# Will this change to a Trainium2 kernel pass its check?

The kernel runs 3 model parts in a row (gptneo, yuan, nllbd) on the 8 cores of one Trainium2 chip. It is written with Tile and Bass and kept as a source tree under src/, which a build step joins into one file. The check builds it, runs it in the instruction-level simulator with the race detector on, and compares the outputs with a reference. The source before the change passes.

## The change

~~~diff
--- a/src/common/arena.py
+++ b/src/common/arena.py
@@ -43,7 +43,7 @@
     "y_pb": (R8 + 13 * KB + 128, (128,), BF),
     "y_pt": (R8 + 13 * KB + 384, (4, 32), BF),
     "y_sq": (R8 + 14 * KB, (2048,), BF),
-    "y_mix": (R8 + 18 * KB, (2, 8, 2, 64), BF),
+    "y_mix": (R8 + 18 * KB, (8, 2, 2, 64), BF),
 }
 NLLBD = {
     "n_rows": (R1, (2, 1024), F32),
@@ -115,9 +115,9 @@
     **{f"n_dn{h}": (2 + h, (512,), F32) for h in range(2)},
     **{f"n_pt{h}": (4 + h, (3, 128), BF) for h in range(2)},
     "n_rowp": (6, (512,), F32),
-    "n_memp": (6, (8, 128), BF),
-    "n_memk": (6, (384,), F32),
-    "n_memv": (6, (3, 128), F32),
+    "n_memp": (7, (8, 128), BF),
+    "n_memk": (3, (384,), F32),
+    "n_memv": (7, (3, 128), F32),
     "n_y": (7, (128,), F32),
 }
 
--- a/src/nllbd/attend.py
+++ b/src/nllbd/attend.py
@@ -54,7 +54,7 @@
             x = pe.matmul(mem["n_mx"][hs, :], value(c)[:, hs], mem["n_pT"][:, h, c, :], start=c == 0, stop=c == BLOCKS[i] - 1)
     x.then_inc(sem["n_mix"], 1)
     act.wait_ge(sem["n_mix"], i + 1)
-    act.wait_ge(sem["sent"], 16 * (6, 8)[i])
+    act.wait_ge(sem["sent"], 16 * (5, 7)[i])
     act.copy(mem["n_mix_own"], mem["n_mx"]).then_inc(sem["n_mixe"], 1)
     pool.wait_ge(sem["n_mixe"], i + 1)
     gather(core, mem["n_mixes"], mem["n_mix_own"], ("n_mix_a", "n_mix_c")[i], "sent", "R p f -> S p R f")
--- a/src/nllbd/ffn.py
+++ b/src/nllbd/ffn.py
@@ -45,5 +45,5 @@
     gather(core, mem["y2"], mem["n_y2_own"], "n_y2_all", "sent", "R p f -> S p R f")
     dve.wait_ge(sem["n_y2_all"], ARRIVED)
     dve.wait_ge(sem["y_y1_all"], ARRIVED)
-    pool.wait_ge(sem["sent"], 192)
+    pool.wait_ge(sem["sent"], 176)
 
--- a/src/nllbd/norm.py
+++ b/src/nllbd/norm.py
@@ -1,7 +1,7 @@
 from src.common.exchange import ARRIVED, gather
 from src.common.types import ACT, ALU, F32
 from src.nllbd.plan import COL, SITES, WIDTH
-BEFORE = (4, 7, 9)
+BEFORE = (3, 6, 8)
 def send(core, i, x, x_bf):
     nc, mem, sem = core.nc, core.mem, core.sem
     pe, act, dve, pool = nc.tensor, nc.scalar, nc.vector, nc.gpsimd
--- a/src/nllbd/plan.py
+++ b/src/nllbd/plan.py
@@ -4,18 +4,21 @@
 SEMS += ["n_ht", "n_hid", "n_dn", "n_dna", "n_dnv", "n_y2", "n_y2e"]
 SITES = ("a", "c", "m")
 SLOTS = [f"n_pay_{s}" for s in SITES] + ["n_mix_a", "n_mix_c", "n_parts", "n_y2_all"]
-W_QKV, W_O, W_CQ, MEM, W_CK, W_CV, W_CO, W_UP, W_DOWN = 29, 32, 33, 34, 35, 36, 37, 38, 39
+MEM, W_CK, W_CV = 25, 26, 27
+W_QKV, W_CQ, W_O, W_CO, W_UP, W_DOWN = 32, 35, 36, 37, 38, 39
 WIDTH = {"a": 384, "c": 128, "m": 512}
 COL = {"a": 0, "c": 384, "m": 512}
 BIAS = {"a": "nllbd_b_q", "c": "nllbd_b_cq", "m": "nllbd_b_up"}
+def rows(core, n):
+    return core.ins["nllbd_w_" + n][:, :].rearrange("(r p) n -> p r n", p=128)
+def sources(core):
+    w = [(core.mem["n_w_" + n], rows(core, n), [("y_proj", 2)]) for n in ("ck", "cv")]
+    return [(core.mem["n_mem"], core.ins["nllbd_mem"][:, :].rearrange("(c p) d -> p c d", p=128), [("y_sc", 32)]), *w]
 def stream(core):
-    mem, ins = core.mem, core.ins
-    by_row = lambda n: ins["nllbd_" + n][:, :].rearrange("(r p) n -> p r n", p=128)
+    mem = core.mem
     after = lambda slot: [(slot, ARRIVED)]
-    loads = [(mem["n_w_qkv"][:, :, 128 * i : 128 * i + 128], by_row("w_" + n), [("y_proj", 2)]) for i, n in enumerate("qkv")]
-    loads += [(mem["n_w_" + n], by_row("w_" + n), after("n_pay_a")) for n in ("o", "cq")]
-    loads += [(mem["n_mem"], ins["nllbd_mem"][:, :].rearrange("(c p) d -> p c d", p=128), after("n_pay_a"))]
-    loads += [(mem["n_w_" + n], by_row("w_" + n), after("n_pay_a")) for n in ("ck", "cv")]
-    loads += [(mem["n_w_" + n], by_row("w_" + n), after("n_pay_c")) for n in ("co", "up")]
-    return loads + [(mem["n_w_down"], by_row("w_down"), after("n_pay_m"))]
+    loads = [(mem["n_w_qkv"][:, :, 128 * i : 128 * i + 128], rows(core, n), []) for i, n in enumerate("qkv")]
+    loads += [(mem["n_w_cq"], rows(core, "cq"), [])]
+    loads += [(mem["n_w_" + n], rows(core, n), after("n_pay_a")) for n in ("o", "co", "up")]
+    return loads + [(mem["n_w_down"], rows(core, "down"), after("n_pay_c"))]
 
--- a/src/nllbd/prepare.py
+++ b/src/nllbd/prepare.py
@@ -12,7 +12,7 @@
             pe.wait_ge(sem[RING_NAMES[load % RING]], 16 * (load // RING + 1))
     pe.wait_ge(sem["y_mix"], 2)
     pe.wait_ge(sem["n_rowe"], 2 * i + j)
-    pe.wait_ge(sem["n_meme"], (0, 3, 5)[i])
+    pe.wait_ge(sem["n_meme"], 5)
     at = first(ROWS, VECTORS[i][j])
     for r in range(8):
         vec = mem["vec_bf"][:, at + r : at + r + 1].to_broadcast([128, 128])
--- a/src/nllbd/sources.py
+++ b/src/nllbd/sources.py
@@ -5,7 +5,6 @@
     pe, dve, mem, sem = core.nc.tensor, core.nc.vector, core.mem, core.sem
     if c == 0:
         pe.wait_ge(sem[RING_NAMES[MEM % RING]], 16 * (MEM // RING + 1))
-        pe.wait_ge(sem["n_rowe"], 2)
     pe.wait_ge(sem["n_meme"], c)
     for r in range(8):
         x = pe.transpose(mem["n_memp"][:, r, :], mem["n_mem"][:, c, 128 * r : 128 * r + 128], mem["ident"])
@@ -16,7 +15,7 @@
     pe, dve, mem, sem = core.nc.tensor, core.nc.vector, core.mem, core.sem
     pe.wait_ge(sem[RING_NAMES[W_CK % RING]], 16 * (W_CK // RING + 1))
     pe.wait_ge(sem["n_meme"], 3)
-    pe.wait_ge(sem["n_rowe"], 4)
+    pe.wait_ge(sem["y_soft"], 20)
     for r in range(8):
         pe.matmul(mem["n_memk"], mem["n_w_ck"][:, r, :], mem["n_memT"][:, r].rearrange("p c t -> p (c t)"), start=r == 0, stop=False)
     at = first(WIDTHS, "nllbd_b_ck")
--- a/src/schedule.py
+++ b/src/schedule.py
@@ -13,7 +13,7 @@
     vectors.load(core)
     loads = gptneo.stream(core)
     stream.issue(core, loads, 0)
-    stream.issue(core, loads + yuan.stream(core, core.nc.sync.partition_id()) + nllbd.stream(core), len(loads))
+    stream.issue(core, loads + yuan.stream(core, core.nc.sync.partition_id(), nllbd.sources(core)) + nllbd.stream(core), len(loads))
     consts.build(core)
     pid = core.nc.gpsimd.partition_id()
     norm.run(core)
@@ -39,13 +39,17 @@
     softmax.run(core, 0)
     scores.cached(core, 1, range(32))
     values.run(core, 0, range(4))
-    values.send(core, 0)
+    values.close(core, 0)
     softmax.run(core, 1)
+    for c in range(3):
+        sources.flip(core, c)
+    sources.keys(core)
+    sources.values(core)
     values.run(core, 1, range(4))
-    values.send(core, 1)
-    output.part(core, 0)
+    values.close(core, 1)
+    values.send(core)
     prepare.row(core, 0, 0)
-    output.part(core, 1)
+    output.run(core)
     output.finish(core)
     decode(core)
 def decode(core):
@@ -56,23 +60,19 @@
     output.spread(core)
     attend.queries(core, 0)
     attend.run(core, 0)
-    for c in range(3):
-        sources.flip(core, c)
+    prepare.row(core, 1, 0)
+    prepare.row(core, 1, 1)
     residual.add(core, 0)
     norms.send(core, 1, mem["n_x"], mem["n_x_bf"])
     residual.keep(core, 0)
-    prepare.row(core, 1, 0)
-    prepare.row(core, 1, 1)
-    sources.keys(core)
+    prepare.row(core, 2, 0)
     norms.project(core, 1)
-    sources.values(core)
     attend.queries(core, 1)
     attend.run(core, 1)
-    prepare.row(core, 2, 0)
+    prepare.row(core, 2, 1)
     residual.add(core, 1)
     norms.send(core, 2, mem["n_x"], mem["n_x_bf"])
     residual.keep(core, 1)
-    prepare.row(core, 2, 1)
     norms.project(core, 2)
     ffn.run(core)
     ffn.reduce(core)
--- a/src/yuan/output.py
+++ b/src/yuan/output.py
@@ -9,19 +9,19 @@
     for c in range(2):
         i = pool.tensor_copy(mem["y0_res"][:, c, :], y0[:, bass.ds(pid * 128 + 1024 * c, 128)])
     i.then_inc(sem["y_res"], 1)
-def part(core, s):
+def run(core):
     pe, mem, sem = core.nc.tensor, core.mem, core.sem
     acc, mix, w = mem["y_y1"], mem["y_mix"], mem["y_w_o"]
-    if s == 0:
-        for i in (W_O, W_O + 1):
-            pe.wait_ge(sem[RING_NAMES[i % RING]], 16 * (i // RING + 1))
-        pe.wait_ge(sem["y_soft"], 20)
-        pe.wait_ge(sem["y_res"], 1)
-        pe.matmul(acc, mem["ident"], mem["y0_res"].rearrange("p c n -> p (c n)"), start=True, stop=False)
-    pe.wait_ge(sem[f"y_mix{s}"], ARRIVED)
-    for k in range(16):
-        i = pe.matmul(acc[64 * s : 64 * s + 64], mix[:, s, k // 2, k % 2, :], w[:, k].rearrange("p c n -> p (c n)"), start=False, stop=k == 15)
-    i.then_inc(sem["y_out"], 1)
+    for i in (W_O, W_O + 1):
+        pe.wait_ge(sem[RING_NAMES[i % RING]], 16 * (i // RING + 1))
+    pe.wait_ge(sem["y_soft"], 20)
+    pe.wait_ge(sem["y_res"], 1)
+    pe.matmul(acc, mem["ident"], mem["y0_res"].rearrange("p c n -> p (c n)"), start=True, stop=False)
+    pe.wait_ge(sem["y_mixes"], ARRIVED)
+    for s in range(2):
+        for k in range(16):
+            i = pe.matmul(acc[64 * s : 64 * s + 64], mix[:, k // 2, s, k % 2, :], w[:, k].rearrange("p c n -> p (c n)"), start=False, stop=k == 15)
+        i.then_inc(sem["y_out"], 1)
 def finish(core):
     dve, mem, sem = core.nc.vector, core.mem, core.sem
     dve.wait_ge(sem["y_out"], 2)
--- a/src/yuan/plan.py
+++ b/src/yuan/plan.py
@@ -2,14 +2,14 @@
 from src.common.exchange import ARRIVED
 SEMS = ["y_kt", "y_kta", "y_ktv", "y_norm", "y_tp", "y_hTa", "y_hTv", "y_proj", "y_rot", "y_qkv", "y_q", "y_qe", "y_sn", "y_sc"]
 SEMS += ["y_qx", "y_soft", "y_exp", "y_pn", "y_mx", "y_mix", "y_out", "y_y1", "y_res"]
-SLOTS = ["y_mix0", "y_mix1", "y_y1_all"]
-W_QKV, K0, V0, W_O, V1 = 8, 11, 19, 23, 25
+SLOTS = ["y_mixes", "y_y1_all"]
+W_QKV, K0, V0, W_O, SOURCES, V1 = 8, 11, 19, 23, 25, 28
 BANKS = 32
 def cache(core, which, chunk):
     src = core.ins[f"yuan_{which}_past"][:, :, :, :].rearrange("(n l) h (s j) e -> (l h s) n (j e)", l=2, j=4)
     dst = core.mem[f"y_{which}{chunk // 4}"]
     return dst[:, 8 * (chunk % 4) : 8 * (chunk % 4) + 8, :], src[:, 8 * chunk : 8 * chunk + 8, :]
-def stream(core, pid):
+def stream(core, pid, sources):
     mem, ins = core.mem, core.ins
     w = [(mem["y_w_qkv"][:, :, i, :], ins[f"yuan_w_{n}"][:, :].rearrange("(k p) n -> p k n", p=128), []) for i, n in enumerate("qkv")]
     k = [(*cache(core, "k", c), []) for c in range(8)]
@@ -21,5 +21,5 @@
         cols = ins["yuan_w_o"][:, bass.ds(pid * 128 + 1024 * c, 128)].rearrange("(k p) n -> p k n", p=128)
         w_o.append((mem["y_w_o"][:, :, c, :], cols, [("y_proj", 2)]))
     w[2][2].append(("g_y0_all", ARRIVED))
-    return w + k + v[:4] + w_o + v[4:]
+    return w + k + v[:4] + w_o + sources + v[4:]
 
--- a/src/yuan/values.py
+++ b/src/yuan/values.py
@@ -16,13 +16,15 @@
                 x = pe.matmul(acc[:, g::32], v[:, g, 128 * j : 128 * j + 128], px[:, g, j, :], start=g == j == 0, stop=j == 3, skip_group_check=True)
     if chunks[-1] == 3:
         x.then_inc(sem["y_mx"], 1)
-def send(core, s):
-    dve, pool, mem, sem = core.nc.vector, core.nc.gpsimd, core.mem, core.sem
+def close(core, s):
+    dve, mem, sem = core.nc.vector, core.mem, core.sem
     dve.wait_ge(sem["y_soft"], 10 * s + 10)
     dve.wait_ge(sem["y_mx"], s + 1)
     own = mem["y_mix_own"][:, s].rearrange("p h (g l) -> p h g l", l=2)
     pv = mem["y_pv"].rearrange("p (h g l) -> p h g l", h=2, l=2)
     dve.tensor_tensor(own, mem[f"y_mx{s}"].rearrange("p (l h g) -> p h g l", l=2, h=2), pv, ALU.add).then_inc(sem["y_mix"], 1)
-    pool.wait_ge(sem["y_mix"], s + 1)
-    gather(core, mem["y_mix"][:, s].rearrange("p r h b -> p r (h b)"), mem["y_mix_own"][:, s].rearrange("p h b -> p (h b)"), f"y_mix{s}", "sent", "R p f -> S p R f")
+def send(core):
+    core.nc.gpsimd.wait_ge(core.sem["y_mix"], 2)
+    own = core.mem["y_mix_own"].rearrange("p s h b -> p (s h b)")
+    gather(core, core.mem["y_mix"].rearrange("p r s h b -> p r (s h b)"), own, "y_mixes", "sent", "R p f -> S p R f")
 
~~~

## Review

The change moves three PSUM tiles to banks 7 and 3, merges two gathers and reorders loads. What does the memory map in src/common/arena.py place at the offsets of the loaded tiles?

~~~text
$ cat -n src/common/arena.py | sed -n '1,80p'
1	from src.common.types import BF, F32
2	KB = 1024
3	R1, R2, R3, R4, R5, R6, R7, R8 = (k * KB for k in (0, 32, 64, 88, 120, 152, 160, 162))
4	TOP = 204 * KB
5	REGIONS = {
6	    "g_w_up": (R1, (16, 1024), BF),
7	    "g_w_down": (R2, (8, 2048), BF),
8	    "y_k0": (R4, (32, 512), BF),
9	    "y_w_qkv": (R3, (16, 3, 256), BF),
10	    "y_k1": (R1, (32, 512), BF),
11	    "y_v0": (R2, (32, 512), BF),
12	    "y_v1": (R5, (32, 512), BF),
13	    "y_w_o": (R3, (16, 2, 128), BF),
14	    "n_w_qkv": (R3 + 8 * KB, (8, 384), BF),
15	    **{f"n_w_{n}": (R3 + k * KB, (8, 128), BF) for n, k in (("o", 14), ("ck", 16), ("cv", 18), ("cq", 20), ("co", 22))},
16	    "n_w_up": (R4, (8, 512), BF),
17	    "n_w_down": (R4 + 8 * KB, (4, 1024), BF),
18	    "n_mem": (R4 + 16 * KB, (3, 1024), BF),
19	    "n_memT": (R4 + 22 * KB, (8, 3, 128), BF),
20	    "y_qx": (R6, (32, 128), BF),
21	    "y_px": (R7, (32, 4, 4), BF),
22	}
23	GPTNEO = {
24	    "g_x": (R8, (2048,), BF),
25	    "g_xn": (R8 + 4 * KB, (2048,), BF),
26	    "g_hT": (R8 + 8 * KB, (16, 128), BF),
27	    "g_hidT": (R8 + 12 * KB, (8, 128), BF),
28	    "g_part": (R8 + 14 * KB, (8, 256), BF),
29	    "g_got": (R8 + 18 * KB, (8, 256), BF),
30	}
31	YUAN = {
32	    "y_y0T": (R8, (16, 128), BF),
33	    "y_t1": (R8 + 4 * KB, (4, 2, 64), F32),
34	    "y_t2": (R8 + 6 * KB, (4, 2, 64), F32),
35	    "y_qkv": (R8 + 8 * KB, (6, 128), BF),
36	    "y_qm": (R8 + 9 * KB + 512, (2, 128), BF),
37	    "y_km": (R8 + 10 * KB, (2, 128), BF),
38	    "y_vT": (R8 + 10 * KB + 512, (2, 128), BF),
39	    "y_diag": (R8 + 11 * KB, (128,), BF),
40	    "y_pv": (R8 + 11 * KB + 512, (128,), F32),
41	    "y_s": (R8 + 12 * KB, (132,), F32),
42	    "y_p": (R8 + 12 * KB + 544, (132,), F32),
43	    "y_pb": (R8 + 13 * KB + 128, (128,), BF),
44	    "y_pt": (R8 + 13 * KB + 384, (4, 32), BF),
45	    "y_sq": (R8 + 14 * KB, (2048,), BF),
46	    "y_mix": (R8 + 18 * KB, (2, 8, 2, 64), BF),
47	}
48	NLLBD = {
49	    "n_rows": (R1, (2, 1024), F32),
50	    "n_z": (R1 + 8 * KB, (512,), F32),
51	    "n_out": (R1 + 10 * KB, (512,), BF),
52	    "n_got": (R1 + 11 * KB, (8, 140), BF),
53	    "n_mixes": (R1 + 14 * KB, (8, 128), BF),
54	    "n_p": (R1 + 16 * KB, (2, 384), F32),
55	    "n_pb": (R1 + 19 * KB, (2, 384), BF),
56	    "n_pT": (R1 + 21 * KB, (2, 3, 128), BF),
57	    "n_part": (R1 + 23 * KB, (8, 128), BF),
58	    "n_parts": (R1 + 25 * KB, (8, 128), BF),
59	    "y2": (R1 + 27 * KB, (8, 128), BF),
60	    "n_hidT": (R1 + 29 * KB, (4, 128), BF),
61	    "n_x": (R1 + 30 * KB, (128,), F32),
62	    "n_x_bf": (R1 + 30 * KB + 512, (128,), BF),
63	    "n_x_lo": (R1 + 30 * KB + 768, (128,), BF),
64	    "n_y2_own": (R1 + 31 * KB, (128,), BF),
65	    "n_qT": (R1 + 31 * KB + 256, (128,), BF),
66	    "n_kT": (R1 + 31 * KB + 512, (128,), BF),
67	    "n_mix_own": (R1 + 31 * KB + 768, (128,), BF),
68	    "n_pay": (R4 + 28 * KB, (140,), BF),
69	    "n_ckT": (R4 + 29 * KB, (384,), BF),
70	    "n_cv": (R4 + 30 * KB, (3, 128), BF),
71	}
72	KEPT = {
73	    "y0": (R8 + 22 * KB, (8, 256), BF),
74	    "y1": (R8 + 26 * KB, (8, 256), BF),
75	    "brow": (R8 + 30 * KB, (3072,), BF),
76	    "y0_own": (R8 + 36 * KB, (256,), BF),
77	    "y_mix_own": (R8 + 36 * KB + 512, (2, 2, 64), BF),
78	    "y1_own": (R8 + 37 * KB, (256,), BF),
79	    "y0_res": (R8 + 37 * KB + 512, (2, 128), BF),
80	    "x_own": (R8 + 38 * KB, (256,), BF),
~~~

The map puts n_w_ck and n_w_cv over y_w_qkv in R3, and n_mem, n_memT, n_ckT and n_cv over y_k0 in R4. What do the rest of the map and the PSUM banks show?

~~~text
$ cat -n src/common/arena.py | sed -n '80,150p'
80	    "x_own": (R8 + 38 * KB, (256,), BF),
81	    "vrow": (R8 + 38 * KB + 512, (128,), BF),
82	    "mask": (R8 + 38 * KB + 768, (128,), BF),
83	    "ident": (R8 + 39 * KB, (128,), BF),
84	    "ones": (R8 + 39 * KB + 256, (128,), BF),
85	    "cs": (R8 + 39 * KB + 512, (2, 64), BF),
86	    "vec": (R8 + 40 * KB, (96,), F32),
87	    "vec_bf": (R8 + 40 * KB + 384, (96,), BF),
88	    "small": (R8 + 40 * KB + 576, (40,), F32),
89	    "half": (R8 + 40 * KB + 736, (1,), F32),
90	    "gown": (R8 + 40 * KB + 768, (3,), F32),
91	}
92	SBUF = REGIONS | GPTNEO | YUAN | NLLBD | KEPT
93	PSUM = {
94	    "vec_p": (7, (96,), BF),
95	    "cs_p": (7, (128,), F32),
96	    **{f"t{i}": (i, (4, 128), BF) for i in range(4)},
97	    **{f"g_dn{i}": (i, (2, 256), F32) for i in range(4)},
98	    **{f"g_up{i}": (4 + i, (4, 128), F32) for i in range(2)},
99	    "g_y0": (6, (256,), F32),
100	    **{f"y_kt{i}": ((4, 5, 7)[i], (2, 512), BF) for i in range(3)},
101	    "y_qk": (6, (4, 2, 64), F32),
102	    "y_v": (0, (256,), F32),
103	    "y_tp": (1, (6, 128), BF),
104	    "y_sn": (1, (2, 128), F32),
105	    "y_pn": (1, (128,), F32),
106	    **{f"y_sc{i}": (2 + i, (4, 4, 32), F32) for i in range(2)},
107	    **{f"y_mx{i}": ((0, 6)[i], (128,), F32) for i in range(2)},
108	    "y_y1": (2, (256,), F32),
109	    "n_u": (0, (512,), F32),
110	    "n_mx": (0, (128,), F32),
111	    "n_payp": (1, (128,), BF),
112	    "n_tp": (1, (2, 128), BF),
113	    "n_htp": (1, (4, 128), BF),
114	    **{f"n_sc{h}": (2 + h, (384,), F32) for h in range(2)},
115	    **{f"n_dn{h}": (2 + h, (512,), F32) for h in range(2)},
116	    **{f"n_pt{h}": (4 + h, (3, 128), BF) for h in range(2)},
117	    "n_rowp": (6, (512,), F32),
118	    "n_memp": (6, (8, 128), BF),
119	    "n_memk": (6, (384,), F32),
120	    "n_memv": (6, (3, 128), F32),
121	    "n_y": (7, (128,), F32),
122	}
~~~

What order do the engines follow in src/schedule.py before the change, around the moved calls?

~~~text
$ cat -n src/schedule.py | sed -n '1,80p'
1	from src.common import consts, exchange, stream, vectors
2	from src.gptneo import down, norm, reduce, up
3	from src.gptneo import plan as gptneo
4	from src.nllbd import attend, ffn, prepare, residual, sources
5	from src.nllbd import norm as norms
6	from src.nllbd import plan as nllbd
7	from src.yuan import keys, output, project, rotary, scores, softmax, values
8	from src.yuan import plan as yuan
9	SEMS = consts.NAMES + stream.RING_NAMES + vectors.NAMES + gptneo.SEMS + yuan.SEMS + nllbd.SEMS
10	SLOTS = exchange.SLOTS + gptneo.SLOTS + yuan.SLOTS + nllbd.SLOTS
11	def run(core):
12	    gptneo.load_input(core)
13	    vectors.load(core)
14	    loads = gptneo.stream(core)
15	    stream.issue(core, loads, 0)
16	    stream.issue(core, loads + yuan.stream(core, core.nc.sync.partition_id()) + nllbd.stream(core), len(loads))
17	    consts.build(core)
18	    pid = core.nc.gpsimd.partition_id()
19	    norm.run(core)
20	    gptneo.own_input(core, pid)
21	    vectors.own_gains(core, pid)
22	    consts.build_late(core)
23	    up.run(core)
24	    vectors.spread_turns(core)
25	    down.run(core)
26	    reduce.send_parts(core)
27	    reduce.run(core)
28	    output.residual(core, pid)
29	    project.run(core)
30	    rotary.turn(core)
31	    rotary.flip(core)
32	    rotary.expand(core, 0)
33	    scores.new(core)
34	    keys.transpose(core, range(0, 16))
35	    for n in range(16, 32):
36	        scores.cached(core, 0, [2 * n - 32, 2 * n - 31])
37	        keys.transpose(core, [n])
38	    rotary.expand(core, 1)
39	    softmax.run(core, 0)
40	    scores.cached(core, 1, range(32))
41	    values.run(core, 0, range(4))
42	    values.send(core, 0)
43	    softmax.run(core, 1)
44	    values.run(core, 1, range(4))
45	    values.send(core, 1)
46	    output.part(core, 0)
47	    prepare.row(core, 0, 0)
48	    output.part(core, 1)
49	    output.finish(core)
50	    decode(core)
51	def decode(core):
52	    mem = core.mem
53	    norms.send(core, 0, mem["y1_own"][:, 0:128], mem["y1_own"][:, 0:128])
54	    prepare.row(core, 0, 1)
55	    norms.project(core, 0)
56	    output.spread(core)
57	    attend.queries(core, 0)
58	    attend.run(core, 0)
59	    for c in range(3):
60	        sources.flip(core, c)
61	    residual.add(core, 0)
62	    norms.send(core, 1, mem["n_x"], mem["n_x_bf"])
63	    residual.keep(core, 0)
64	    prepare.row(core, 1, 0)
65	    prepare.row(core, 1, 1)
66	    sources.keys(core)
67	    norms.project(core, 1)
68	    sources.values(core)
69	    attend.queries(core, 1)
70	    attend.run(core, 1)
71	    prepare.row(core, 2, 0)
72	    residual.add(core, 1)
73	    norms.send(core, 2, mem["n_x"], mem["n_x_bf"])
74	    residual.keep(core, 1)
75	    prepare.row(core, 2, 1)
76	    norms.project(core, 2)
77	    ffn.run(core)
78	    ffn.reduce(core)
~~~

Bank 7 also holds y_kt2 and n_y, and bank 3 also holds y_sc1 and n_sc1; open hazards are n_memp against y_kt2, n_memk against y_sc1, n_mem over y_k0, n_w_ck over y_w_qkv, merged gather and sent counts, and load order. What do the source routines wait for?

~~~text
$ cat -n src/nllbd/sources.py | sed -n '1,60p'
1	from src.common.stream import RING, RING_NAMES
2	from src.common.vectors import WIDTHS, first
3	from src.nllbd.plan import MEM, W_CK, W_CV
4	def flip(core, c):
5	    pe, dve, mem, sem = core.nc.tensor, core.nc.vector, core.mem, core.sem
6	    if c == 0:
7	        pe.wait_ge(sem[RING_NAMES[MEM % RING]], 16 * (MEM // RING + 1))
8	        pe.wait_ge(sem["n_rowe"], 2)
9	    pe.wait_ge(sem["n_meme"], c)
10	    for r in range(8):
11	        x = pe.transpose(mem["n_memp"][:, r, :], mem["n_mem"][:, c, 128 * r : 128 * r + 128], mem["ident"])
12	    x.then_inc(sem["n_mem"], 1)
13	    dve.wait_ge(sem["n_mem"], c + 1)
14	    dve.tensor_copy(mem["n_memT"][:, :, c, :], mem["n_memp"]).then_inc(sem["n_meme"], 1)
15	def keys(core):
16	    pe, dve, mem, sem = core.nc.tensor, core.nc.vector, core.mem, core.sem
17	    pe.wait_ge(sem[RING_NAMES[W_CK % RING]], 16 * (W_CK // RING + 1))
18	    pe.wait_ge(sem["n_meme"], 3)
19	    pe.wait_ge(sem["n_rowe"], 4)
20	    for r in range(8):
21	        pe.matmul(mem["n_memk"], mem["n_w_ck"][:, r, :], mem["n_memT"][:, r].rearrange("p c t -> p (c t)"), start=r == 0, stop=False)
22	    at = first(WIDTHS, "nllbd_b_ck")
23	    pe.matmul(mem["n_memk"], mem["brow"][0:1, at : at + 128], mem["ones"][0:1, 0:1].to_broadcast([1, 384]), start=False, stop=True).then_inc(sem["n_mem"], 1)
24	    dve.wait_ge(sem["n_mem"], 4)
25	    dve.tensor_copy(mem["n_ckT"], mem["n_memk"]).then_inc(sem["n_meme"], 1)
26	def values(core):
27	    pe, dve, mem, sem = core.nc.tensor, core.nc.vector, core.mem, core.sem
28	    pe.wait_ge(sem[RING_NAMES[W_CV % RING]], 16 * (W_CV // RING + 1))
29	    pe.wait_ge(sem["n_meme"], 4)
30	    at = first(WIDTHS, "nllbd_b_cv")
31	    for c in range(3):
32	        for r in range(8):
33	            pe.matmul(mem["n_memv"][:, c, :], mem["n_memT"][:, r, c, :], mem["n_w_cv"][:, r, :], start=c == 0 and r == 0, stop=False, skip_group_check=True)
34	        x = pe.matmul(mem["n_memv"][:, c, :], mem["ones"][0:1, :], mem["brow"][0:1, at : at + 128], start=False, stop=True, skip_group_check=True)
35	    x.then_inc(sem["n_mem"], 1)
36	    dve.wait_ge(sem["n_mem"], 5)
37	    dve.tensor_copy(mem["n_cv"], mem["n_memv"]).then_inc(sem["n_meme"], 1)
~~~

How does src/common/stream.py issue the loads, and on which queue and ring?

~~~text
$ cat -n src/common/stream.py | sed -n '1,50p'
1	RING = 8
2	RING_NAMES = [f"ring{i}" for i in range(RING)]
3	def issue(core, loads, start):
4	    sync = core.nc.sync
5	    for i, (dst, src, credits) in enumerate(loads[start:], start):
6	        if i >= RING:
7	            sync.wait_ge(core.sem[RING_NAMES[i % RING]], 16 * (i // RING))
8	        for name, value in credits:
9	            sync.wait_ge(core.sem[name], value)
10	        sync.dma_start(dst, src).then_inc(core.sem[RING_NAMES[i % RING]], 16)
~~~

The load indices are also consumed by prepare. What does src/nllbd/prepare.py wait for, and who writes n_rowp?

~~~text
$ cat -n src/nllbd/prepare.py | sed -n '1,40p'
1	from src.common.stream import RING, RING_NAMES
2	from src.common.vectors import ROWS, WIDTHS, first
3	from src.nllbd.plan import BIAS, COL, SITES, W_CQ, W_QKV, W_UP, WIDTH
4	LOADS = ((W_QKV, W_QKV + 1, W_QKV + 2), (W_CQ,), (W_UP,))
5	VECTORS = [(f"nllbd_g_{s}", f"nllbd_b_{s}") for s in SITES]
6	def row(core, i, j):
7	    pe, act, mem, sem = core.nc.tensor, core.nc.scalar, core.mem, core.sem
8	    site = SITES[i]
9	    w, ps, cols = mem[("n_w_qkv", "n_w_cq", "n_w_up")[i]], mem["n_rowp"][:, : WIDTH[site]], slice(COL[site], COL[site] + WIDTH[site])
10	    if j == 0:
11	        for load in LOADS[i]:
12	            pe.wait_ge(sem[RING_NAMES[load % RING]], 16 * (load // RING + 1))
13	    pe.wait_ge(sem["y_mix"], 2)
14	    pe.wait_ge(sem["n_rowe"], 2 * i + j)
15	    pe.wait_ge(sem["n_meme"], (0, 3, 5)[i])
16	    at = first(ROWS, VECTORS[i][j])
17	    for r in range(8):
18	        vec = mem["vec_bf"][:, at + r : at + r + 1].to_broadcast([128, 128])
19	        x = pe.matmul(ps, vec, w[:, r, :], start=r == 0, stop=r == 7 and j == 0)
20	    if j == 1:
21	        b = first(WIDTHS, BIAS[site])
22	        x = pe.matmul(ps, mem["ones"][0:1, :], mem["brow"][0:1, b : b + WIDTH[site]], start=False, stop=True)
23	    x.then_inc(sem["n_rows"], 1)
24	    act.wait_ge(sem["n_rows"], 2 * i + j + 1)
25	    act.copy(mem["n_rows"][:, j, cols], ps).then_inc(sem["n_rowe"], 1)
~~~

The bank 3 and bank 7 hazards need the readers of y_sc1 and y_kt2. Which waits and increments does src/yuan/scores.py hold?

~~~text
$ cat -n src/yuan/scores.py | sed -n '1,70p'
1	from src.yuan.keys import emptied_by_dve
2	def cached(core, s, groups):
3	    pe, mem, sem = core.nc.tensor, core.mem, core.sem
4	    acc = mem[f"y_sc{s}"].rearrange("p j i c -> p (j i c)")
5	    if groups[0] == 0:
6	        pe.wait_ge(sem["y_qx"], s + 1)
7	    for g in groups:
8	        n = 16 * s + g // 2
9	        if g % 2 == 0:
10	            if n % 3 == 1:
11	                pe.wait_ge(sem["y_kta"], n // 3 + 1)
12	            else:
13	                pe.wait_ge(sem["y_ktv"], emptied_by_dve(n))
14	        pe.matmul(acc, mem["y_qx"][:, g, :], mem[f"y_k{s}"][:, g, :], start=g == 0, stop=g == 31).then_inc(sem["y_sc"], 1)
15	def new(core):
16	    pe, mem, sem = core.nc.tensor, core.mem, core.sem
17	    pe.wait_ge(sem["y_qe"], 1)
18	    for s in range(2):
19	        i = pe.matmul(mem["y_sn"][:, s, :], mem["y_qm"][:, s, :], mem["y_km"][:, s, :], start=True, stop=True)
20	    i.then_inc(sem["y_sn"], 1)
~~~

The same bank hazards also depend on the softmax. Which increments of y_soft does src/yuan/softmax.py make, and what does it read?

~~~text
$ cat -n src/yuan/softmax.py | sed -n '1,70p'
1	from src.common.types import ACT, ALU, FREE
2	SCALE = 0.088388348
3	def run(core, s):
4	    nc, mem, sem = core.nc, core.mem, core.sem
5	    pe, act, dve = nc.tensor, nc.scalar, nc.vector
6	    sc, row, p, pb, pt, small, diag = (mem[n] for n in (f"y_sc{s}", "y_s", "y_p", "y_pb", "y_pt", "small", "y_diag"))
7	    at, soft = 10 * s, sem["y_soft"]
8	    dve.wait_ge(sem["y_sn"], 1)
9	    dve.scalar_tensor_tensor(p[:, 0:128], mem["y_sn"][:, s, :], 1.0, mem["ident"], ALU.mult, ALU.mult, accum_out=row[:, 128:129])
10	    dve.wait_ge(sem["y_sc"], 32 * s + 32)
11	    for i in range(4):
12	        quad = slice(32 * i, 32 * i + 32)
13	        x = dve.tensor_copy(row[quad, 0:128].rearrange("p (j c) -> p j c", j=4), sc[quad, :, i, :])
14	    x.then_inc(soft, 1)
15	    dve.wait_ge(soft, at + 1)
16	    dve.reduce_max(small[:, 4:5], row[:, 0:129], FREE).then_inc(soft, 1)
17	    dve.wait_ge(soft, at + 2)
18	    dve.tensor_scalar(small[:, 5:6], small[:, 4:5], -SCALE, None, ALU.mult).then_inc(soft, 1)
19	    act.wait_ge(soft, at + 3)
20	    act.activation(p[:, 0:129], row[:, 0:129], ACT.Exp, bias=small[:, 5:6], scale=SCALE, accum_out=small[:, 6:7]).then_inc(sem["y_exp"], 1)
21	    dve.wait_ge(sem["y_exp"], s + 1)
22	    dve.reciprocal(small[:, 7:8], small[:, 6:7]).then_inc(soft, 1)
23	    dve.wait_ge(soft, at + 4)
24	    dve.tensor_scalar(pb, p[:, 0:128], small[:, 7:8], None, ALU.mult).then_inc(soft, 1)
25	    dve.tensor_scalar(small[:, 8:9], p[:, 128:129], small[:, 7:8], None, ALU.mult).then_inc(soft, 1)
26	    dve.wait_ge(soft, at + 5)
27	    dve.transpose(pt.rearrange("p j g -> p (j g)"), pb).then_inc(soft, 1)
28	    dve.wait_ge(soft, at + 6)
29	    dve.tensor_scalar(diag, mem["ident"], small[:, 8:9], None, ALU.mult).then_inc(soft, 1)
30	    dve.wait_ge(soft, at + 7)
31	    dve.wait_ge(sem["y_mx"], s)
32	    dve.wait_ge(sem["zeros"], 1)
33	    for i in range(4):
34	        quad = slice(32 * i, 32 * i + 32)
35	        x = dve.tensor_copy(mem["y_px"][quad, :, :, i], pt[quad].rearrange("p j g -> p g j"))
36	    x.then_inc(soft, 1)
37	    pe.wait_ge(soft, at + 8)
38	    pe.matmul(mem["y_pn"], mem["ones"], diag, start=True, stop=True).then_inc(sem["y_pn"], 1)
39	    dve.wait_ge(sem["y_pn"], s + 1)
40	    pn = mem["y_pn"].rearrange("p (l h g) -> p h g l", l=2, h=2)
41	    vT = mem["y_vT"].rearrange("p h (s g l) -> p s h g l", s=2, l=2)[:, s]
42	    dve.tensor_tensor(mem["y_pv"].rearrange("p (h g l) -> p h g l", h=2, l=2), pn, vT, ALU.mult).then_inc(soft, 1)
~~~

The y_kt2 side of bank 7 is open. Who writes and reads y_kt0 to y_kt2 in src/yuan/keys.py, and what do they signal?

~~~text
$ cat -n src/yuan/keys.py | sed -n '1,50p'
1	from src.common.stream import RING, RING_NAMES
2	from src.yuan.plan import K0
3	def emptied_by_dve(n):
4	    return 2 * (n // 3) + (1 if n % 3 == 0 else 2)
5	def transpose(core, banks):
6	    nc, mem, sem = core.nc, core.mem, core.sem
7	    pe, act, dve = nc.tensor, nc.scalar, nc.vector
8	    for n in banks:
9	        if n % 4 == 0:
10	            i = K0 + n // 4
11	            pe.wait_ge(sem[RING_NAMES[i % RING]], 16 * (i // RING + 1))
12	        if n >= 3:
13	            if n % 3 == 1:
14	                pe.wait_ge(sem["y_kta"], n // 3)
15	            else:
16	                pe.wait_ge(sem["y_ktv"], emptied_by_dve(n - 3))
17	        elif n == 2:
18	            pe.wait_ge(sem["vec"], 5)
19	        ps = mem[f"y_kt{n % 3}"]
20	        for g in (2 * n, 2 * n + 1):
21	            for j in range(4):
22	                at = slice(128 * j, 128 * j + 128)
23	                i = pe.transpose(ps[:, g % 2, at], mem[f"y_k{g // 32}"][:, g % 32, at], mem["ident"])
24	        i.then_inc(sem["y_kt"], 1)
25	        out = mem[f"y_k{n // 16}"][:, 2 * n % 32 : 2 * n % 32 + 2, :]
26	        eng = act if n % 3 == 1 else dve
27	        eng.wait_ge(sem["y_kt"], n + 1)
28	        if n % 3 == 1:
29	            act.copy(out, ps).then_inc(sem["y_kta"], 1)
30	        else:
31	            dve.tensor_copy(out, ps).then_inc(sem["y_ktv"], 1)
~~~

Loads 25 to 27 now follow y_sc 32 and y_proj 2, and cached(1) on the tensor engine waits for key copies up to n=31 before the flips; sent counts remain open. Which lines of src wait on or gather through sent or the y_mix slots?

~~~text
$ grep -rnE '"sent"|y_mix[01s{"]|gather\(|scatter\(|ARRIVED' src
src/gptneo/reduce.py:2:from src.common.exchange import ARRIVED, gather, scatter
src/gptneo/reduce.py:7:    scatter(core, core.mem["g_got"], core.mem["g_part"], "g_parts", "sent", "R p S f -> S p R f", None)
src/gptneo/reduce.py:16:    pe.wait_ge(sem["g_parts"], ARRIVED)
src/gptneo/reduce.py:23:    gather(core, y0, y0_own, "g_y0_all", "sent", "R p f -> S p R f")
src/nllbd/norm.py:1:from src.common.exchange import ARRIVED, gather
src/nllbd/norm.py:12:        eng.wait_ge(sem["sent"], 16 * BEFORE[i])
src/nllbd/norm.py:20:    gather(core, mem["n_got"].bitcast(F32), pay.bitcast(F32), f"n_pay_{SITES[i]}", "sent", "R p f -> S p R f")
src/nllbd/norm.py:28:    dve.wait_ge(sem[f"n_pay_{site}"], ARRIVED)
src/nllbd/norm.py:34:    pe.wait_ge(sem[f"n_pay_{site}"], ARRIVED)
src/nllbd/plan.py:1:from src.common.exchange import ARRIVED
src/nllbd/plan.py:14:    after = lambda slot: [(slot, ARRIVED)]
src/nllbd/ffn.py:1:from src.common.exchange import ARRIVED, gather, scatter
src/nllbd/ffn.py:28:    scatter(core, mem["n_parts"], mem["n_part"], "n_parts", "sent", "R p S f -> S p R f", None)
src/nllbd/ffn.py:38:    pe.wait_ge(sem["n_parts"], ARRIVED)
src/nllbd/ffn.py:45:    gather(core, mem["y2"], mem["n_y2_own"], "n_y2_all", "sent", "R p f -> S p R f")
src/nllbd/ffn.py:46:    dve.wait_ge(sem["n_y2_all"], ARRIVED)
src/nllbd/ffn.py:47:    dve.wait_ge(sem["y_y1_all"], ARRIVED)
src/nllbd/ffn.py:48:    pool.wait_ge(sem["sent"], 192)
src/nllbd/prepare.py:13:    pe.wait_ge(sem["y_mix"], 2)
src/nllbd/attend.py:57:    act.wait_ge(sem["sent"], 16 * (6, 8)[i])
src/nllbd/attend.py:60:    gather(core, mem["n_mixes"], mem["n_mix_own"], ("n_mix_a", "n_mix_c")[i], "sent", "R p f -> S p R f")
src/nllbd/residual.py:1:from src.common.exchange import ARRIVED
src/nllbd/residual.py:19:    pe.wait_ge(sem[("n_mix_a", "n_mix_c")[i]], ARRIVED)
src/common/arena.py:46:    "y_mix": (R8 + 18 * KB, (2, 8, 2, 64), BF),
src/common/exchange.py:1:SLOTS = ["sent"]
src/common/exchange.py:2:ARRIVED = 16
src/common/exchange.py:3:LANDING = ["g_got", "y0", "y_mix", "y1", "n_got", "n_mixes", "n_parts", "y2"]
src/common/exchange.py:6:def gather(core, out, own, arrived, sent, pattern):
src/common/exchange.py:8:def scatter(core, out, parts, arrived, sent, pattern, sizes):
src/yuan/output.py:2:from src.common.exchange import ARRIVED, gather
src/yuan/output.py:7:    pool.wait_ge(sem["g_y0_all"], ARRIVED)
src/yuan/output.py:14:    acc, mix, w = mem["y_y1"], mem["y_mix"], mem["y_w_o"]
src/yuan/output.py:21:    pe.wait_ge(sem[f"y_mix{s}"], ARRIVED)
src/yuan/output.py:30:    gather(core, core.mem["y1"], core.mem["y1_own"], "y_y1_all", "sent", "R p f -> S p R f")
src/yuan/values.py:25:    dve.tensor_tensor(own, mem[f"y_mx{s}"].rearrange("p (l h g) -> p h g l", l=2, h=2), pv, ALU.add).then_inc(sem["y_mix"], 1)
src/yuan/values.py:26:    pool.wait_ge(sem["y_mix"], s + 1)
src/yuan/values.py:27:    gather(core, mem["y_mix"][:, s].rearrange("p r h b -> p r (h b)"), mem["y_mix_own"][:, s].rearrange("p h b -> p (h b)"), f"y_mix{s}", "sent", "R p f -> S p R f")
src/yuan/project.py:2:from src.common.exchange import ARRIVED
src/yuan/project.py:11:    act.wait_ge(sem["g_y0_all"], ARRIVED)
src/yuan/project.py:17:    pe.wait_ge(sem["g_y0_all"], ARRIVED)
(44 lines in all)
~~~

The grep showed sent waits in norm.py, attend.py and ffn.py. Which increments of y_proj follow the last read of y_w_qkv in src/yuan/project.py?

~~~text
$ cat -n src/yuan/project.py | sed -n '1,60p'
1	from src.common import flip
2	from src.common.exchange import ARRIVED
3	from src.common.stream import RING, RING_NAMES
4	from src.common.types import ACT, ALU
5	from src.common.vectors import ROWS, first
6	from src.yuan.plan import W_QKV
7	def run(core):
8	    nc, mem, sem = core.nc, core.mem, core.sem
9	    pe, act, dve, pool = nc.tensor, nc.scalar, nc.vector, nc.gpsimd
10	    y0, y0T, small, w = mem["y0"].rearrange("p r n -> p (r n)"), mem["y_y0T"], mem["small"], mem["y_w_qkv"]
11	    act.wait_ge(sem["g_y0_all"], ARRIVED)
12	    act.activation(mem["y_sq"], y0, ACT.Square, accum_out=small[:, 0:1]).then_inc(sem["y_norm"], 1)
13	    dve.wait_ge(sem["y_norm"], 1)
14	    dve.tensor_scalar(small[:, 1:2], small[:, 0:1], 1.0 / 2048, 1e-6, ALU.mult, ALU.add).then_inc(sem["y_norm"], 1)
15	    pool.wait_ge(sem["y_norm"], 2)
16	    pool.tensor_tensor(small[:, 2:3], small[:, 1:2], mem["half"], ALU.pow).then_inc(sem["y_norm"], 1)
17	    pe.wait_ge(sem["g_y0_all"], ARRIVED)
18	    flip.blocks(core, y0, y0T, mem["vec"][:, first(ROWS, "yuan_g_a") :][:, 0:16], None, "y_tp", "y_hTa", "y_hTv")
19	    for i in (W_QKV, W_QKV + 1):
20	        pe.wait_ge(sem[RING_NAMES[i % RING]], 16 * (i // RING + 1))
21	    pe.wait_ge(sem["g_y0"], 1)
22	    pe.wait_ge(sem["y_hTa"], 2)
23	    pe.wait_ge(sem["y_hTv"], 2)
24	    qk, v = mem["y_qk"].rearrange("p a b c -> p (a b c)"), mem["y_v"]
25	    for k in range(16):
26	        i = pe.matmul(qk, y0T[:, k, :], w[:, k, 0:2, :].rearrange("p a n -> p (a n)"), start=k == 0, stop=k == 15)
27	    i.then_inc(sem["y_proj"], 1)
28	    i = W_QKV + 2
29	    pe.wait_ge(sem[RING_NAMES[i % RING]], 16 * (i // RING + 1))
30	    for k in range(16):
31	        i = pe.matmul(v, y0T[:, k, :], w[:, k, 2, :], start=k == 0, stop=k == 15)
32	    i.then_inc(sem["y_proj"], 1)
~~~

project.py raises y_proj after the last w read. Does the changed kernel pass the check?

## Verdict

1. The change loads n_mem, n_w_ck and n_w_cv earlier (loads 25 to 27), prepares the memory keys and values before values.run 1, moves three PSUM tiles, and merges two gathers.
2. n_mem and n_memT lie over y_k0, formerly guarded by n_pay_a. y_sc 32 now means that cached(0) has read every y_k0 group; it needs no load after 25, so no cycle appears.
3. n_w_ck, n_w_cv, n_w_qkv and n_w_cq lie over y_w_qkv. The sync engine has waited for y_proj 2, raised after the last weight read in project.py.
4. The risk that weighs most is the banks. Bank 7: cached(1), ahead of the flips on the tensor engine, waits for the copy of n=29, the last in y_kt2. Bank 3: keys waits for y_soft 20, past the y_sc1 copies (11). n_sc1 follows n_meme 4, and n_y follows the n_meme 5 wait in prepare.row. Bank 6: n_rowp waits for y_mix 2.
5. Sent: parts, y0 and y_mixes give 3; with n_pay_a, y1 and n_mix_a 6; with n_pay_c and n_mix_c 8; with n_pay_m, n_parts and y2 11, which is 176.
6. The layout r s h b agrees between sender, y_mix and matmul.
7. Besides the ring waits, W_UP has the credit n_pay_a and W_DOWN the credit n_pay_c; both payloads are sent before the tensor engine blocks on the loads. Indices 32 to 39 match the list. No hazard fires.

Forecast: passes.

## The check

~~~text
tile_stack_gptneo_yuan_nllbd.py: 32 modules, 1038 lines
Relative error of output 0 in the simulator: 2.730e-03
Relative error of output 1 in the simulator: 3.998e-03
Relative error of output 2 in the simulator: 6.298e-03
1 passed
~~~

## What the pass rests on

The check passed, with errors of 2.730e-03, 3.998e-03 and 6.298e-03. The y_soft 20 wait in keys is likely covered by n_meme 3, as both come from the vector engine in order, so the y_sc 32 credit weighs more. Does the check fail once y_proj 2 replaces that credit on n_mem?

In src/nllbd/plan.py the credit y_sc 32 guards y_k0. The n_mem load writes R4 + 16 KB to R4 + 22 KB, which are groups 16 to 21 of y_k0 at 1 KB each. Without the credit the sync engine has y_proj 2 and the ring waits before load 25, and neither follows the transposes, the copies back or the reads by cached(0). The load should overlap those accesses: either the race detector reports it, or a read of y_k0 finds bytes written as n_mem.

~~~diff
--- a/src/nllbd/plan.py
+++ b/src/nllbd/plan.py
@@ -13,7 +13,7 @@
     return core.ins["nllbd_w_" + n][:, :].rearrange("(r p) n -> p r n", p=128)
 def sources(core):
     w = [(core.mem["n_w_" + n], rows(core, n), [("y_proj", 2)]) for n in ("ck", "cv")]
-    return [(core.mem["n_mem"], core.ins["nllbd_mem"][:, :].rearrange("(c p) d -> p c d", p=128), [("y_sc", 32)]), *w]
+    return [(core.mem["n_mem"], core.ins["nllbd_mem"][:, :].rearrange("(c p) d -> p c d", p=128), [("y_proj", 2)]), *w]
 def stream(core):
     mem = core.mem
     after = lambda slot: [(slot, ARRIVED)]
~~~

The check should fail in the simulator, most likely with a race condition between the n_mem load on the sync queue and accesses to y_k0; a conflicting read of y_k0 is the second possibility. No deadlock should occur.

~~~text
tile_stack_gptneo_yuan_nllbd.py: 32 modules, 1038 lines
E   concourse.bass_interp.WorkerRaceCondition: Worker process crashed during simulation: 1 (exit code 1), 2 (exit code 1), 3 (exit code 1), 4 (exit code 1), 5 (exit code 1), 6 (exit code 1), 7 (exit code 1), 8 (exit code 1)
E   Worker 1 raised bass_rust.RaceCondition: Single-core race (core 0)
E   WRITE(timed_kernel/n_mem_148) without proper synchronization with prior op READ(timed_kernel/y_k0_150) which is PE instruction #317, but this WRITE is only synchronized with PE instructions through #244. The current op is SDMA packets on HWDGE queue of SP (qSPDynamicHW) engines 0,1,2,3,4,5,6,7,8,9,10,11,12,13,14,15 (#24 on engine 0).
E   Prior Instruction I-775 :  PE Matmult wait:S[y_ktv]>=4 out=[dt.bfloat16@bank7_set:[[1024, 128], [1, 128]]] in=[dt.bfloat16@timed_kernel/ident_237_set:[[128, 128], [1, 128]], dt.bfloat16@timed_kernel/y_k0_150_set+8192:[[16384, 128], [1, 128]]] start_tensor_calc=True stop_tensor_calc=True is_transpose=True tile_size=(128, 128) tile_position=(0, 0)  layer=timed_kernel
E   Current Instruction I-202 :  SP DMACopy wait:S[y_proj]>=2 out=[dt.bfloat16@timed_kernel/n_mem_148_set:[[3072, 128], [1024, 3], [1, 1024]]] in=[dt.bfloat16@nllbd_mem_set:[[1024, 128], [131072, 3], [1, 1024]]] queue=qSPDynamicHW mode=Copy oob_is_err=True cce_op=AluOpType.bypass single_packet=False ant_dge_precooked=True  update:S[ring1]+=16 layer=timed_kernel
E   Prior READ AP: PhysicalAccessPattern(ap=[[16384, 128], [1, 128]], offset=8192, dtype=dt.bfloat16, dynamic_ap_info=None, memref='timed_kernel/y_k0_150', memsetref='timed_kernel/y_k0_150_set', shape_register=None, bass_ap=None)
E   Current WRITE AP: PhysicalAccessPattern(ap=[[3072, 128], [1024, 3], [1, 1024]], offset=0, dtype=dt.bfloat16, dynamic_ap_info=None, memref='timed_kernel/n_mem_148', memsetref='timed_kernel/n_mem_148_set', shape_register=None, bass_ap=None)
E   Shadow view of prior READ:600
E   Shadow view of current WRITE:939
E   Prior Instruction Traceback:
E     File "test_sim_stack_gptneo_yuan_nllbd.py", line 1161, in test_tile_stack_gptneo_yuan_nllbd
E       _rtest()
E     File "test_sim_stack_gptneo_yuan_nllbd.py", line 867, in test_tile_stack_gptneo_yuan_nllbd
E       _ret = tile_stack_gptneo_yuan_nllbd_kernel(tc, ins, outs)
E     File "src/main.py:21, in tile_stack_gptneo_yuan_nllbd_kernel
E       schedule__run(core)
E     File "src/schedule.py:34, in schedule__run
E       yuan_keys__transpose(core, range(0, 16))
E     File "src/yuan/keys.py:23, in yuan_keys__transpose
E       i = pe.transpose(ps[:, g % 2, at], mem[f"y_k{g // 32}"][:, g % 32, at], mem["ident"])
E   Current Instruction Traceback:
E     File "test_sim_stack_gptneo_yuan_nllbd.py", line 1161, in test_tile_stack_gptneo_yuan_nllbd
E       _rtest()
E     File "test_sim_stack_gptneo_yuan_nllbd.py", line 867, in test_tile_stack_gptneo_yuan_nllbd
E       _ret = tile_stack_gptneo_yuan_nllbd_kernel(tc, ins, outs)
E     File "src/main.py:21, in tile_stack_gptneo_yuan_nllbd_kernel
E       schedule__run(core)
E     File "src/schedule.py:16, in schedule__run
E       common_stream__issue(core, loads + yuan_plan__stream(core, core.nc.sync.partition_id(), nllbd_plan__sources(core)) + nllbd_plan__stream(core), len(loads))
E     File "src/common/stream.py:10, in common_stream__issue
E       sync.dma_start(dst, src).then_inc(core.sem[common_stream__RING_NAMES[i % common_stream__RING]], 16)
E   caused by RuntimeError: in instruction I-202: OpDebugInfo(OpDebugInfoData { op_name: None, tensorizer_id: None, filename: Some("tile_stack_gptneo_yuan_nllbd.py"), lineno: Some(206), bass_funcname: Some("common_stream__issue"), kernel_name: Some("test_tile_stack_gptneo_yuan_nllbd:timed_kernel"), 
E   (The other workers' errors are in this exception's `raised`, and on stderr.)
1 failed
~~~

## Why

The changed kernel passes, and one mechanism behind that is the y_sc 32 credit on the n_mem load in src/nllbd/plan.py. In src/common/arena.py, n_mem lies over y_k0, and the credit holds the load on the sync queue until scores.cached(0) has raised y_sc 32 times. With y_proj 2 in its place, worker 1 raised RaceCondition: the n_mem write was not ordered after a tensor engine transpose of y_k0 (src/yuan/keys.py line 23). The runs do not isolate the bank moves, the merged gather or the lowered sent counts.

In these runs, the n_mem load over y_k0 raced when its credit came before the key transposes, and held when it came after the reads of y_k0.

Read before the verdict: src/common/arena.py:1-80, src/common/arena.py:80-150, src/schedule.py:1-80, src/nllbd/sources.py:1-60, src/common/stream.py:1-50, src/nllbd/prepare.py:1-40, src/yuan/scores.py:1-70, src/yuan/softmax.py:1-70, src/yuan/keys.py:1-50, src/yuan/project.py:1-60.
